# Will this change to a Trainium2 kernel pass its check?

The kernel runs 3 model parts in a row (f5, fnetb, gmlpl) on the 8 cores of one Trainium2 chip. It is written with Tile and Bass and kept as a source tree under src/, which a build step joins into one file. The check builds it, runs it in the instruction-level simulator with the race detector on, and compares the outputs with a reference. The source before the change passes.

## The change

~~~diff
--- a/src/fnetb/load.py
+++ b/src/fnetb/load.py
@@ -1,6 +1,5 @@
 from src.common import bias
 from src.common.ctx import ALU
-from src.common.pe import warm
 from src.fnetb.config import HALF, NORMS, W_COS, W_DOWN, W_SIN, W_UP
 def fourier(k):
     W_COS.load(k, k.ins["fnetb_cos_d"])
@@ -27,7 +26,6 @@
     for i, name in enumerate(VECTORS[n]):
         ps = k.arena.bank("fb.spread", i)[:, 0, :HALF]
         nc.tensor.matmul(ps, lhsT=k["c.half"][:], rhs=k["fb.vec"][:, 5 * n + i, :], start=True, stop=True)
-        warm(k, 0.22, "fb.warm")
         if name.startswith("bdown"):
             nc.vector.tensor_tensor(out=k["fb.bb"][:, n, :], in0=ps, in1=k[f"fb.b_a{n}"][:], op=ALU.add)
         elif i % 2:
--- a/src/fnetb/plan.py
+++ b/src/fnetb/plan.py
@@ -6,11 +6,11 @@
     Slot("fb.ct", (128, 512), BF16, "f5.attend", "f5.hand"),
     Slot("fb.cst", (128, 4, 128), BF16, "f5.down", "fb.mix1"),
     Slot("fb.vec", (2, 10, HALF), BF16, "f5.attend", "fb.down0"),
-    *[Slot(f"fb.{v}_{n}", (128, HALF), BF16, "f5.down", "fb.down1") for v in "gb" for n in NORMS],
+    *[Slot(f"fb.{v}_{n}", (128, HALF), BF16, "f5.proj", "fb.down1") for v in "gb" for n in NORMS],
     *W_UP[0].slots("f5.attend", "fb.up0"),
     *W_DOWN[0].slots("f5.proj", "fb.down0"),
     *W_UP[1].slots("f5.up", "fb.up1", "fb.mix0", (1, 2)),
-    *W_DOWN[1].slots("fb.mix0", "fb.down1", "fb.mix1", (2, 3, 4, 5)),
+    *W_DOWN[1].slots("fb.mix0", "fb.down1", "fb.mix1", (4, 5)),
     *[Slot(f"fb.x{n}", (128, 4, 768), BF16, first, last) for n, first, last in ((0, "f5.attend", "g.out"), (1, "f5.hand", "fb.mix1"))],
     Slot("fb.own", (128, HALF), F32, "f5.hand", "fb.mix1"),
     Slot("fb.ab", (128, KD, 128), BF16, "fb.mix0", "fb.mix1"),
@@ -19,7 +19,7 @@
     Slot("fb.xg", (128, HALF), F32, "fb.mix0", "fb.down1"),
     Slot("fb.xa", (128, HALF), BF16, "fb.mix0", "fb.down1"),
     Slot("fb.res", (128, HALF), F32, "fb.mix0", "fb.down1"),
-    Slot("fb.bb", (128, 2, HALF), F32, "f5.down", "fb.down1"),
+    Slot("fb.bb", (128, 2, HALF), F32, "f5.proj", "fb.down1"),
     Slot("fb.x1T", (128, KD, OWN), BF16, "fb.mix0", "fb.up1"),
     Slot("fb.y1T", (128, KD, OWN), BF16, "f5.hand", "fb.up1"),
     Slot("fb.hidT", (128, KH, OWN), BF16, "fb.up0", "fb.down1"),
@@ -31,8 +31,8 @@
 ]
 BANKS = {
     "fb.cst": Banks((4,), 1, BF16),
-    "fb.spread": Banks((5, 6, 7)),
-    "fb.warm": Banks((3,)),
+    "fb.spread": Banks((2, 3, 7)),
+    "fb.warm": Banks((1,)),
     "fb.tokens": Banks((0, 1, 2, 3)),
     "fb.channels": Banks((4,)),
     "fb.moments": Banks((5,)),
--- a/src/gmlpl/config.py
+++ b/src/gmlpl/config.py
@@ -14,4 +14,7 @@
 }
 ROWS = {"g_a0": (0, 8), "b_a0": (8, 8), "g_s0": (16, 3), "b_s0": (19, 3), "b_in0": (22, 3)}
 N_ROWS = 25
+def column(k, name, i):
+    at = ROWS[name][0] + i
+    return k["g.cols"][:, at : at + 1]
 
--- a/src/gmlpl/inner.py
+++ b/src/gmlpl/inner.py
@@ -2,11 +2,8 @@
 from src.common.ctx import ACT, ALU
 from src.common.norm import center, moments, rstd
 from src.common.pe import accumulate, transpose, warm
-from src.gmlpl.config import CH, KC, KD, ROWS, W_U, W_V
+from src.gmlpl.config import CH, KC, KD, W_U, W_V, column
 ORDER = (0, 6, 1, 7, 2, 3, 4, 5)
-def column(k, name, i):
-    at = ROWS[name][0] + i
-    return k["g.cols"][:, at : at + 1]
 def norm(k):
     nc, x, xn = k.nc, k["g.x"], k["g.xn"]
     banks = [k.arena.bank("g.xT", b)[:, 0, :].rearrange("p (c t) -> p c t", t=256) for b in range(3)]
--- a/src/gmlpl/load.py
+++ b/src/gmlpl/load.py
@@ -11,8 +11,7 @@
         vec = ins[f"gmlpl_{name}"]
         load_rows(k, k["g.rows"], [(row, own(pid, vec, 0) if name == "b_in0" else vec[:])], pool)
     pool.dma_start(out=k["g.wp"][:], in_=ins["gmlpl_w_pos0"].rearrange("(j p) s -> p j s", p=128))
-    pool.dma_start(out=k["g.smallb"][:, 0:CH], in_=ins["gmlpl_b_s0"][:].unsqueeze(0))
-    pool.dma_start(out=k["g.smallb"][:, 512:768], in_=ins["gmlpl_b_pos0"].rearrange("t one -> one t"))
+    bias.load(k, "g.pos", 0, 2048, ins["gmlpl_b_pos0"].rearrange("t one -> (t one)"), pool)
 def biases(k):
     pool = k.nc.gpsimd
     bias.load(k, "g.v", 3, 0, own(k.pid["pool"], k.ins["gmlpl_b_in0"], H), pool)
--- a/src/gmlpl/outer.py
+++ b/src/gmlpl/outer.py
@@ -3,8 +3,7 @@
 from src.common.ctx import ALU
 from src.common.norm import center, rstd
 from src.common.pe import accumulate, warm
-from src.gmlpl.config import KC, W_OUT
-from src.gmlpl.inner import column
+from src.gmlpl.config import KC, W_OUT, column
 def gate(k):
     nc, st = k.nc, k["g.stat"]
     for j in range(2):
--- a/src/gmlpl/plan.py
+++ b/src/gmlpl/plan.py
@@ -4,14 +4,13 @@
     *W_U.slots("fb.down1", "g.in"),
     *W_V.slots("fb.mix1", "g.in"),
     *W_OUT.slots("fb.down1", "g.out"),
-    Slot("g.rows", (32, 128), BF16, "f5.proj", "fb.mix1"),
-    Slot("g.cols", (128, N_ROWS), F32, "fb.down0", "g.out"),
-    Slot("g.wp", (128, 2, 256), BF16, "f5.proj", "fb.mix1"),
-    Slot("g.wpT", (128, 2, 256), BF16, "fb.down0", "g.out"),
-    Slot("g.small", (1, 1024), F32, "fb.down1", "g.out"),
-    Slot("g.smallb", (1, 1024), BF16, "f5.proj", "g.out"),
-    Slot("g.ones", (128, 1), BF16, "fb.down0", "g.out"),
-    Slot("g.add", (128, KC, 256), F32, "fb.down0", "g.out"),
+    Slot("g.rows", (32, 128), BF16, "f5.attend", "f5.hand"),
+    Slot("g.cols", (128, N_ROWS), F32, "f5.hand", "g.out"),
+    Slot("g.wp", (128, 2, 256), BF16, "f5.attend", "f5.hand"),
+    Slot("g.wpT", (128, 2, 256), BF16, "f5.hand", "g.out"),
+    Slot("g.ones", (128, 128), BF16, "f5.hand", "f5.hand"),
+    Slot("g.pos", (128, 256), F32, "f5.hand", "f5.hand"),
+    Slot("g.add", (128, KC, 256), F32, "f5.hand", "g.out"),
     Slot("g.x", (128, 2, 768), BF16, "fb.down0", "g.out"),
     Slot("g.x8", (128, 2, 1024), BF16, "g.in", "g.out"),
     Slot("g.stat", (128, 2, 32), F32, "g.in", "g.out"),
@@ -32,8 +31,7 @@
 BANKS = {
     "g.wpT": Banks((6,), 1, BF16),
     "g.cols": Banks((7,)),
-    "g.row": Banks((6,)),
-    "g.add": Banks((0, 1, 7)),
+    "g.add": Banks((0, 6)),
     "g.xT": Banks((0, 1, 2), 1, BF16),
     "g.warm": Banks((5,)),
     "g.v": Banks((3, 4)),
--- a/src/gmlpl/position.py
+++ b/src/gmlpl/position.py
@@ -1,7 +1,8 @@
+from src.common import bias
 from src.common.ctx import ALU
-from src.common.pe import transpose
+from src.common.pe import accumulate, transpose
 from src.common.rows import columns
-from src.gmlpl.config import CH, KC, N_ROWS
+from src.gmlpl.config import KC, N_ROWS, column
 def mask(k):
     wp = k["g.wp"]
     k.nc.gpsimd.affine_select(
@@ -16,18 +17,13 @@
             transpose(k, ps[:, s, 128 * t : 128 * t + 128], wp[:, t, 128 * s : 128 * s + 128])
     nc.vector.tensor_copy(out=wpT[:], in_=ps)
 def added(k):
-    nc, small, raw = k.nc, k["g.small"], k["g.smallb"]
+    nc, rows, pos = k.nc, k.arena.bank("g.add", 0)[:, 0, :256], k.arena.bank("g.add", 1)[:, 0, :256]
     nc.vector.memset(k["g.ones"][:], 1.0)
-    ps = k.arena.bank("g.row")
-    for s in range(2):
-        nc.tensor.matmul(ps[0:1, 0, :256], lhsT=k["g.ones"][:], rhs=k["g.wpT"][:, s, :], start=s == 0, stop=s == 1)
-    nc.vector.tensor_copy(out=small[:, 768:1024], in_=ps[0:1, 0, :256])
-    nc.vector.tensor_copy(out=small[:, 0:CH], in_=raw[:, 0:CH])
-    nc.vector.tensor_copy(out=small[:, 512:768], in_=raw[:, 512:768])
-    ones = k["c.idf"][0:1, 0:1].broadcast_to([1, 128])
+    accumulate(k, rows, [(k["g.ones"][:], k["g.wpT"][:, s, :]) for s in range(2)])
+    accumulate(k, pos, [bias.pair(k, "g.pos", 128, 0, 256)])
+    nc.scalar.copy(out=k["g.pos"][:], in_=pos)
     for m in range(KC):
-        ps = k.arena.bank("g.add", m)
-        nc.tensor.matmul(ps[:, 0, :256], lhsT=small[:, 128 * m : 128 * m + 128], rhs=small[:, 768:1024], start=True, stop=False)
-        nc.tensor.matmul(ps[:, 0, :256], lhsT=ones, rhs=small[:, 512:768], start=False, stop=True)
-        nc.vector.tensor_copy(out=k["g.add"][:, m, :], in_=ps[:, 0, :256])
+        nc.vector.scalar_tensor_tensor(
+            out=k["g.add"][:, m, :], in0=rows, scalar=column(k, "b_s0", m), in1=k["g.pos"][:], op0=ALU.mult, op1=ALU.add
+        )
 
--- a/src/schedule.py
+++ b/src/schedule.py
@@ -42,26 +42,29 @@
     g_load.biases(k)
     fb_load.rows(k)
     fb_load.vectors(k)
+    g_load.small(k)
     fb_load.fourier(k)
     fb_load.up(k, 0, (0, 1))
     attend.run(k)
     k.stream.pause(k.exchange.last)
     fb_load.up(k, 0, (2,))
     fb_load.down(k, 0)
-    k.exchange.ready(*(k[name][:] for name in ("f5.g2T", "f5.take", "fb.x0", "f5.side", "f5.low")), sends=6)
+    k.exchange.ready(*(k[name][:] for name in ("f5.g2T", "f5.take", "fb.x0")), sends=5)
+    position.mask(k)
     proj.gate(k, 0)
+    fb_load.spread(k, 0)
     proj.run(k)
-    g_load.small(k)
-    position.mask(k)
     ffn.run(k)
     k.stream.pause(arrived=k["f5.g2T"][0:1, 0, 0:1])
     fb_load.up(k, 1, (0,))
     fb_hand.enter(k)
-    hand.send(k)
     k.stream.pause(arrived=k["fb.x0"][0:1, 0, 0:1])
-    k.exchange.ready(k["fb.y1T"][:], k["fb.take"][:], k["fb.x1"][:], sends=4)
+    k.exchange.ready(*(k[name][:] for name in ("fb.y1T", "fb.take", "f5.side", "f5.low", "fb.x1")), sends=5)
     fb_mix.prepare(k)
-    fb_load.spread(k, 0)
+    fb_load.spread(k, 1)
+    position.prepare(k)
+    position.added(k)
+    warm(k, 1.2, "fb.warm")
 def fnetb(k):
     for n in range(2):
         fb_mix.run(k, n)
@@ -69,38 +72,39 @@
             fb_load.up(k, 1, (1, 2))
             fb_load.down(k, 1, (0, 1))
         else:
-            fb_load.down(k, 1, (2, 3, 4, 5))
+            fb_load.down(k, 1, (4, 5))
             g_load.half(k, "v")
         fb_norm.run(k, f"a{n}", k["fb.xa"][:], k["fb.res"][:], k["fb.bb"][:, n, :])
         fb_ffn.enter(k)
         k.stream.pause(arrived=k["fb.y1T"][0:1, 0, 0:1])
-        hand.store(k) if n else hand.store_next(k)
+        if n:
+            hand.store_next(k)
+        else:
+            fb_load.down(k, 1, (2, 3))
         fb_ffn.run(k, n)
         if n == 0:
+            hand.send(k)
             fb_norm.run(k, "b0", k["fb.x2"][:], k["fb.own"][:], k["fb.b_b0"][:])
             fb_hand.again(k)
             k.stream.pause(arrived=k["fb.x1"][0:1, 0, 0:1])
             k.exchange.ready(*(k[name][:] for name in TAIL), sends=8)
-            position.prepare(k)
-            fb_load.spread(k, 1)
-            warm(k, 2.2, "fb.warm")
+            warm(k, 3.0, "fb.warm")
         else:
             fb_norm.run(k, "b1", k["fb.x2"][:])
             fb_hand.leave(k)
             k.stream.pause(arrived=k["g.x"][0:1, 0, 0:1])
             g_load.half(k, "u")
             g_load.out(k)
-            position.added(k)
-            warm(k, 1.5, "g.warm")
+            warm(k, 0.6, "g.warm")
 def gmlpl(k):
     inner.norm(k)
     inner.gate_half(k)
     fb_hand.send(k)
     k.stream.pause(arrived=k["g.bns"][0:1, 0, 0, 0:1].bitcast(BF16))
     fb_hand.store(k)
+    hand.store(k)
     outer.residual(k)
     inner.other_half(k)
-    warm(k, 3.0, "g.warm2")
     outer.gate(k)
     outer.project(k)
     outer.finish(k)
~~~

## Review

The diff moves tile lifetimes, PSUM banks, exchange.ready counts and DMA order. The first question is which files src/ holds and where the arena, exchange and stream are written.

~~~text
$ wc -l src/*
    1 src/NAME
  206 src/build.py
   75 src/common/arena.py
   14 src/common/bias.py
   46 src/common/consts.py
   25 src/common/ctx.py
   66 src/common/exchange.py
   18 src/common/norm.py
    4 src/common/order.py
   13 src/common/pe.py
   26 src/common/pipeline.py
    8 src/common/rows.py
   20 src/common/stream.py
   18 src/common/tables.py
   27 src/common/weights.py
   15 src/f5/angles.py
  119 src/f5/attend.py
   25 src/f5/config.py
   55 src/f5/ffn.py
   50 src/f5/front.py
   10 src/f5/hand.py
   31 src/f5/load.py
   28 src/f5/mod.py
   27 src/f5/norm1.py
   82 src/f5/plan.py
   35 src/f5/proj.py
   56 src/f5/qkv.py
   13 src/fnetb/config.py
   55 src/fnetb/ffn.py
   25 src/fnetb/hand.py
   36 src/fnetb/load.py
   30 src/fnetb/mix.py
   25 src/fnetb/norm.py
   44 src/fnetb/plan.py
   16 src/gmlpl/config.py
   47 src/gmlpl/inner.py
   25 src/gmlpl/load.py
   48 src/gmlpl/outer.py
   46 src/gmlpl/plan.py
   32 src/gmlpl/position.py
   11 src/main.py
  106 src/schedule.py
 1659 total
~~~

The list of files named src/common/exchange.py as 66 lines. How does exchange.py use the sends argument that the change sets from 6 to 5 and from 4 to 5?

~~~text
$ cat -n src/common/exchange.py | sed -n '1,66p'
1	import concourse.bass as bass
2	from concourse import mybir
3	from concourse.replica_groups import CoreAddress, get_dma_mask_from_physical, logical_to_physical_core_id
4	from src.common.ctx import CORES
5	from src.common.order import until
6	ALL = [list(range(CORES))]
7	ROOT = 0
8	def rank_of(arm):
9	    return arm.logical % CORES
10	def route(arm, rank):
11	    target = logical_to_physical_core_id(arm.logical - rank_of(arm) + rank, arm.node_id_4)
12	    at = CoreAddress.from_physical(target)
13	    return dict(pid=at.pnc, routing_id=at.rid, dma_engine_mask=get_dma_mask_from_physical(arm.pa.phys, target))
14	class Exchange:
15	    def __init__(self, tc):
16	        self.tc, self.block, self.cc, self.sent, self.last = tc, None, None, 0, None
17	    def ready(self, *outs, sends=1):
18	        self.block = self.tc.collective(replica_groups=ALL, shared_outs=list(outs), sems=sends)
19	        self.cc, self.sent = self.block.__enter__(), 0
20	    def _send(self, parts, how, sizes, behind=None):
21	        got, inc = self.cc.sems[self.sent], 0
22	        for out, mine, pattern in parts:
23	            inc += self.cc.remote_dma_broadcast_einops(out, mine, remote_sem=got, sizes=sizes, **{how: pattern})
24	            if behind is not None:
25	                until(self, self.cc.last_trigger.ins, behind)
26	        self.last = self.cc.last_trigger
27	        self.cc.wait_inc(got, inc, acquire=[out for out, _, _ in parts])
28	        self._next()
29	    def _next(self):
30	        self.sent += 1
31	        if self.sent == len(self.cc.sems):
32	            self.block.__exit__(None, None, None)
33	    def gather(self, parts, behind=None, **sizes):
34	        self._send(parts, "repeat", sizes, behind)
35	    def arms(self, *engines):
36	        for arm in self.tc.SwitchCoreId([getattr(mybir.EngineType, e) for e in engines], n=128):
37	            yield arm, rank_of(arm)
38	    def to_partner(self, parts):
39	        got = self.cc.sems[self.sent]
40	        for arm, rank in self.arms("Pool"):
41	            how = route(arm, rank ^ 1)
42	            assert how["dma_engine_mask"] == 0xFFFF
43	            to = dict(rid=how["routing_id"], pnc=how["pid"], write_sem=got.sem)
44	            pieces = [([bass.Src(mine)], [bass.Dst(out, **to)]) for out, mine in parts]
45	            self.cc.remote_dma_fused([bass.RemoteDMATransfer(dma_engine_mask=0xFFFF, pieces=pieces)])
46	        self.cc.wait_inc(got, 16, acquire=[out for out, _ in parts])
47	        self._next()
48	    def to_root(self, outs, parts, own=True):
49	        got = self.cc.sems[self.sent]
50	        for arm, rank in self.arms("Pool"):
51	            how = route(arm, ROOT)
52	            if own or rank != ROOT:
53	                to = dict(rid=how["routing_id"], pnc=how["pid"], write_sem=got.sem)
54	                pieces = [([bass.Src(mine)], [bass.Dst(view(rank), **to)]) for view, mine in parts]
55	                self.cc.remote_dma_fused([bass.RemoteDMATransfer(dma_engine_mask=how["dma_engine_mask"], pieces=pieces)])
56	            if rank == ROOT:
57	                base, node = arm.logical - rank, arm.node_id_4
58	                cores = [logical_to_physical_core_id(base + r, node) for r in range(CORES) if own or r != ROOT]
59	                self.cc.wait_inc(got, sum(get_dma_mask_from_physical(c, arm.pa.phys).bit_count() for c in cores), acquire=list(outs))
60	        self._next()
61	    def store(self, parts):
62	        for _, rank in self.arms("SP"):
63	            for out, in_ in parts if rank == ROOT else ():
64	                self.tc.nc.sync.dma_start(out=out, in_=in_)
65	    def scatter(self, parts, **sizes):
66	        self._send(parts, "rearrange", sizes)
~~~

exchange.py closes the collective block when sent equals the sends count. Until which stages does src/f5/plan.py keep f5.side and f5.low, and which slots and banks overlap the moved stages?

~~~text
$ cat -n src/f5/plan.py | sed -n '1,80p'
1	from src.common.arena import BF16, F32, Banks, Slot
2	from src.f5.config import HALF, KD, KH, OWN, T, TILES, W_DOWN, W_MOD, W_O, W_UP
3	SLOTS = [
4	    Slot("f5.cond", (KD, 128), BF16, "start", "f5.front"),
5	    Slot("f5.urows", (KH, 128), BF16, "f5.attend", "f5.proj"),
6	    Slot("f5.bup", (128, KH), F32, "f5.proj", "f5.down"),
7	    Slot("f5.ccols", (128, KD), F32, "start", "f5.front"),
8	    Slot("f5.rows", (64, 128), BF16, "start", "f5.front"),
9	    Slot("f5.cols", (128, 64), F32, "f5.front", "f5.qkv"),
10	    *W_MOD.slots("start", "f5.front"),
11	    *[Slot(f"f5.x{q}", (128, 1024), BF16, "start", "f5.front") for q in range(TILES)],
12	    Slot("f5.wqkv", (128, 3, KD, 128), BF16, "start", "f5.qkv"),
13	    Slot("f5.cs", (128, 2, TILES, 32), BF16, "start", "f5.front"),
14	    Slot("f5.own", (OWN, 1024), BF16, "f5.attend", "f5.proj"),
15	    *W_O.slots("f5.qkv", "f5.proj"),
16	    *W_UP.slots("f5.qkv", "f5.up"),
17	    *W_DOWN.slots("f5.qkv", "f5.down"),
18	    Slot("f5.silu", (128, 3, KD), F32, "f5.front", "f5.front"),
19	    Slot("f5.silub", (128, KD), BF16, "f5.front", "f5.front"),
20	    Slot("f5.modrow", (1, 768), F32, "f5.front", "f5.front"),
21	    Slot("f5.modrows", (48, 128), F32, "start", "f5.front"),
22	    Slot("f5.mod", (128, 48), F32, "f5.front", "f5.down"),
23	    Slot("f5.scale", (128, 2, KD), F32, "f5.front", "f5.up"),
24	    Slot("f5.shiftb", (128, KD), BF16, "f5.front", "f5.qkv"),
25	    Slot("f5.gate", (OWN, 2, 1024), F32, "f5.proj", "f5.down"),
26	    Slot("f5.two", (128, 2, 2, KD), BF16, "f5.qkv", "f5.proj"),
27	    Slot("f5.stat", (128, TILES, 24), F32, "f5.front", "f5.front"),
28	    Slot("f5.xn", (128, 3, 1024), BF16, "f5.front", "f5.front"),
29	    Slot("f5.hT", (128, KD, T), BF16, "f5.front", "f5.attend"),
30	    Slot("f5.spread", (128, TILES, 2, 128), BF16, "f5.front", "f5.front"),
31	    Slot("f5.cosT", (128, 2, T), BF16, "f5.front", "f5.qkv"),
32	    Slot("f5.wf", (128, 3, KD, 128), BF16, "f5.qkv", "f5.attend"),
33	    Slot("f5.bqkv", (128, 3), F32, "f5.qkv", "f5.attend"),
34	    Slot("f5.bv", (128, 2), BF16, "f5.qkv", "f5.attend"),
35	    Slot("f5.raw", (128, 2, T), BF16, "f5.qkv", "f5.qkv"),
36	    Slot("f5.rot", (128, 2, 2, HALF), BF16, "f5.qkv", "f5.qkv"),
37	    Slot("f5.q0", (128, T), BF16, "start", "f5.attend"),
38	    Slot("f5.q1", (128, T), BF16, "start", "f5.attend"),
39	    Slot("f5.k0", (128, T), BF16, "start", "f5.attend"),
40	    Slot("f5.k1", (128, T), BF16, "start", "f5.attend"),
41	    Slot("f5.v", (128, TILES, 3, 64), BF16, "start", "f5.attend"),
42	    Slot("f5.max", (128, 4, 3, 2), F32, "f5.attend", "f5.attend"),
43	    Slot("f5.maxb", (128, 4, 3), BF16, "f5.attend", "f5.attend"),
44	    Slot("f5.p0", (128, TILES, HALF), BF16, "f5.attend", "f5.attend"),
45	    Slot("f5.p1", (128, TILES, HALF), BF16, "f5.attend", "f5.attend"),
46	    Slot("f5.sum", (128, T), F32, "f5.attend", "f5.attend"),
47	    Slot("f5.mix", (128, T), BF16, "f5.attend", "f5.proj"),
48	    Slot("f5.all", (128, 8, OWN), BF16, "f5.front", "f5.proj"),
49	    Slot("f5.t", (OWN, 1024), F32, "f5.proj", "f5.down"),
50	    Slot("f5.xa", (OWN, 1024), F32, "f5.proj", "f5.down"),
51	    Slot("f5.stat2", (OWN, 24), F32, "f5.proj", "f5.up"),
52	    Slot("f5.xn2", (OWN, 1024), BF16, "f5.proj", "f5.up"),
53	    Slot("f5.h2T", (128, KD, OWN), BF16, "f5.up", "f5.up"),
54	    Slot("f5.g2T", (128, KD, OWN), BF16, "f5.attend", "f5.up"),
55	    Slot("f5.hidT", (128, KH, OWN), BF16, "f5.up", "f5.down"),
56	    Slot("f5.hidU", (128, KH, OWN), BF16, "f5.up", "f5.down"),
57	    Slot("f5.give", (OWN, 1024), BF16, "f5.down", "f5.down"),
58	    Slot("f5.take", (OWN, 1024), BF16, "f5.attend", "f5.down"),
59	    Slot("f5.y", (OWN, 1024), BF16, "f5.down", "g.in"),
60	    Slot("f5.side", (128, 4, 256), BF16, "f5.attend", "g.out"),
61	    Slot("f5.low", (128, 2, 1024), BF16, "f5.attend", "g.out"),
62	]
63	BANKS = {
64	    "f5.mod": Banks((0,), 2),
65	    "f5.cols": Banks((2,)),
66	    "f5.flip": Banks((3, 4, 5), 1, BF16),
67	    "f5.warm": Banks((1,)),
68	    "f5.ring": Banks(tuple(range(1, 5))),
69	    "f5.angle": Banks((6, 7)),
70	    "f5.fold": Banks((7,)),
71	    "f5.warm2": Banks((0,)),
72	    "f5.small": Banks((0, 1)),
73	    "f5.acc": Banks((2, 3)),
74	    "f5.wide": Banks((4, 6), 2),
75	    "f5.gate": Banks((0, 1, 3, 7)),
76	    "f5.bup": Banks((2,)),
77	    "f5.proj": Banks((4, 5, 6)),
78	    "f5.h2T": Banks((1, 2), 1, BF16),
79	    "f5.hid": Banks((0, 1, 2, 3)),
80	    "f5.theirs": Banks((6, 7)),
~~~

f5.side and f5.low live to g.out in src/f5/plan.py lines 60 and 61. What exactly does hand.send send and in which parts?

~~~text
$ cat -n src/f5/hand.py | sed -n '1,10p'
1	def store_next(k):
2	    k.exchange.store([(k.outs[0].rearrange("(j p) c -> p j c", p=128)[:, 2:6, 0:768], k["fb.x0"][:])])
3	def send(k):
4	    y, side, low = k["f5.y"], k["f5.side"], k["f5.low"]
5	    parts = [(lambda r, j=j: side[16 * r : 16 * r + 16, j, :], y[16 * j : 16 * j + 16, 768:1024]) for j in range(4)]
6	    parts += [(lambda r, j=j: low[16 * r : 16 * r + 16, j, :], y[64 + 16 * j : 80 + 16 * j, :]) for j in range(2)]
7	    k.exchange.to_root([side[:], low[:]], parts)
8	def store(k):
9	    out = k.outs[0].rearrange("(j p) c -> p j c", p=128)
10	    k.exchange.store([(out[:, 2:6, 768:1024], k["f5.side"][:]), (out[:, 0:2, :], k["f5.low"][:])])
~~~

hand.send reads f5.y, named in src/f5/hand.py line 4. How many exchanges does src/f5/ffn.py make, and where is f5.y written?

~~~text
$ cat -n src/f5/ffn.py | sed -n '1,55p'
1	from src.common import bias
2	from src.common.ctx import ACT, ALU
3	from src.common.norm import center, rstd
4	from src.common.pe import accumulate, transpose, warm
5	from src.f5.config import KD, KH, OWN, SHIFT2, W_DOWN, W_UP
6	from src.f5.proj import gate, gated
7	CUTS = ((0, 384), (384, 512), (512, 768), (768, 1024))
8	def norm(k):
9	    nc, x, xn, st = k.nc, k["f5.xa"], k["f5.xn2"], k["f5.stat2"]
10	    nc.vector.bn_aggr(out=st[:, 20:22], in_=st[:, 0:18].rearrange("p (c s) -> p c s", s=6))
11	    rstd(k, st[:, 22:23], st[:, 21:22], k["c.eps"][:OWN, 0:1], ACT.Gelu_apprx_tanh)
12	    gate(k, 1)
13	    for half in range(2):
14	        cut = slice(512 * half, 512 * half + 512)
15	        center(k, xn[:, cut], x[:, cut], st[:, 20:21], st[:, 22:23])
16	    warm(k, 1.1, "f5.warm2")
17	    ps = [k.arena.bank("f5.h2T", b)[:, 0, :512].rearrange("p (k t) -> p k t", t=128) for b in range(2)]
18	    for t in range(KD):
19	        transpose(k, ps[t // 4][:, t % 4, :OWN], xn[:, 128 * t : 128 * t + 128])
20	    warm(k, 1.0, "f5.warm2")
21	    for t in range(KD):
22	        src, out = ps[t // 4][:, t % 4, :OWN], k["f5.h2T"][:, t, :]
23	        scale, shift = k["f5.scale"][:, 1, t : t + 1], k["f5.mod"][:, KD * SHIFT2 + t : KD * SHIFT2 + t + 1]
24	        if t >= 5:
25	            nc.scalar.activation(out=out, in_=src, func=ACT.Identity, scale=scale, bias=shift)
26	        else:
27	            nc.vector.tensor_scalar(out=out, in0=src, scalar1=scale, scalar2=shift, op0=ALU.mult, op1=ALU.add)
28	def up(k, x, hid, m, turn):
29	    ps = k.arena.bank("f5.hid", turn)[:, 0, :OWN]
30	    accumulate(k, ps, [(W_UP.view(k, t, 128 * m, 128), x[:, t, :]) for t in range(KD)])
31	    k.tables.activate(hid[:, m, :], ps, ACT.Gelu_apprx_tanh, bias=k["f5.bup"][:, m : m + 1])
32	def down(k, ps, hid, n, more):
33	    pairs = [(hid[:, t, :], W_DOWN.view(k, t, 512 * n, 512)) for t in range(KH)]
34	    accumulate(k, ps, more[0] + pairs + more[1])
35	def run(k):
36	    norm(k)
37	    k.exchange.to_partner([(k["f5.g2T"][:], k["f5.h2T"][:])])
38	    for i, (x, hid) in enumerate((("f5.h2T", "f5.hidT"), ("f5.g2T", "f5.hidU"))):
39	        for m in range(KH):
40	            up(k, k[x], k[hid], m, KH * i + m)
41	    k.tables.swap(ACT.Sqrt)
42	    give, take, nc = k["f5.give"], k["f5.take"], k.nc
43	    for n in range(2):
44	        cut, ps = slice(512 * n, 512 * n + 512), k.arena.bank("f5.theirs", n)[:OWN, 0, :]
45	        down(k, ps, k["f5.hidU"], n, ([], []))
46	        nc.scalar.copy(out=give[:, 512 * n : 512 * n + 224], in_=ps[:, 0:224])
47	        nc.vector.tensor_copy(out=give[:, 512 * n + 224 : 512 * n + 512], in_=ps[:, 224:512])
48	        k.exchange.to_partner([(take[:, cut], give[:, cut])])
49	    sums = [k.arena.bank("f5.ours", n)[:OWN, 0, :] for n in range(2)]
50	    for n in range(2):
51	        cut = slice(512 * n, 512 * n + 512)
52	        down(k, sums[n], k["f5.hidT"], n, ([bias.pair(k, "f5.down", OWN, 512 * n, 512)], [(k["c.idb"][:OWN, :OWN], take[:, cut])]))
53	    for first, last in CUTS:
54	        bank, at = divmod(first, 512)
55	        gated(k, sums[bank][:, at : at + last - first], 1, slice(first, last), k["f5.xa"], k["f5.y"], k.nc.vector)
~~~

f5.y lives to g.in, so hand.send after fb_ffn.run(0) still finds it; ffn.py holds three to_partner sends. hand.send is one to_root over Pool. How does src/common/bias.py place rows, and which width does pair read for g.pos at row 0, column 2048?

~~~text
$ cat -n src/common/bias.py | sed -n '1,14p'
1	from src.common.arena import BF16, Slot
2	ROWS = {}
3	SLOTS = [Slot("c.bias", (128, 4096), BF16, "start", "end")]
4	def clear(k):
5	    k.nc.vector.memset(k["c.bias"][:], 0.0)
6	def load(k, name, row, at, vec, engine):
7	    ROWS[name] = (row, at)
8	    engine.dma_start(out=k["c.bias"][row : row + 1, at : at + vec.shape[0]], in_=vec.unsqueeze(0))
9	def column(k, name, tokens, first):
10	    row, at = ROWS[name]
11	    return k["c.bias"][:, at + first : at + first + 128], k["c.idb"][:, row : row + 1].broadcast_to([128, tokens])
12	def pair(k, name, tokens, first, count):
13	    row, at = ROWS[name]
14	    return k["c.idb"][:, row : row + 1].broadcast_to([128, tokens]), k["c.bias"][:, at + first : at + first + count]
~~~

The bias.py lines are the companion of this look. Which places in src/ load a bias row or read one by pair, and at which rows and columns, so that an overlap with g.pos at 2048 shows?

~~~text
$ grep -rnE 'bias\.(load|pair|clear)|to_partner|to_root|gather\(|scatter\(|exchange\.ready|exchange\.store' src
src/gmlpl/inner.py:38:        accumulate(k, ps, [bias.pair(k, "g.v", 128, 0, CH)] + pairs)
src/gmlpl/inner.py:41:    k.exchange.gather([(k["g.bns"][:], k["g.bn"][:], "R p j s -> S p j R s")])
src/gmlpl/load.py:18:    bias.load(k, "g.v", 3, 0, own(k.pid["pool"], k.ins["gmlpl_b_in0"], H), pool)
src/gmlpl/load.py:20:        bias.load(k, "g.out", 3, at, k.ins["gmlpl_b_out0"][:], pool)
src/gmlpl/outer.py:35:            k.exchange.scatter([(k["g.parts"][:, :, j, :], part[:, j, :], "R p (S c) -> S p R c")])
src/gmlpl/outer.py:43:    accumulate(k, ps, [bias.pair(k, "g.out", 128, 0, 256)] + [(k["c.idb"][:], k["g.parts"][:, r, :, :]) for r in range(8)])
src/gmlpl/outer.py:47:    k.exchange.to_root([out[:]], parts, own=False)
src/gmlpl/outer.py:48:    k.exchange.store([(k.outs[2].rearrange("(j p) c -> p j c", p=128), out[:])])
src/schedule.py:34:    k.exchange.ready(k["f5.modrows"][:])
src/schedule.py:35:    bias.clear(k)
src/schedule.py:51:    k.exchange.ready(*(k[name][:] for name in ("f5.g2T", "f5.take", "fb.x0", "f5.side", "f5.low")), sends=6)
src/schedule.py:62:    k.exchange.ready(k["fb.y1T"][:], k["fb.take"][:], k["fb.x1"][:], sends=4)
src/schedule.py:83:            k.exchange.ready(*(k[name][:] for name in TAIL), sends=8)
src/common/exchange.py:33:    def gather(self, parts, behind=None, **sizes):
src/common/exchange.py:38:    def to_partner(self, parts):
src/common/exchange.py:48:    def to_root(self, outs, parts, own=True):
src/common/exchange.py:65:    def scatter(self, parts, **sizes):
src/fnetb/hand.py:6:        k.exchange.gather([(k["fb.x0"][:, :, cut], y[0:64, cut], BY_TOKEN)], i=16)
src/fnetb/hand.py:12:        k.exchange.gather([(out, k["fb.x2"][64 * h : 64 * h + 64, :], BY_TOKEN)], i=16)
src/fnetb/hand.py:15:    k.exchange.gather([(k["g.x"][:, :, 384 * h : 384 * h + 384], x2[64 * h + 32 : 64 * h + 64, :], BY_TOKEN) for h in range(2)], i=16)
src/fnetb/hand.py:22:    k.exchange.to_root([out[:]], parts)
src/fnetb/hand.py:25:    k.exchange.store([(out[:, 2:4, :], k["g.x"][:]), (out[:, 0:2, :], k["fb.out"][:])])
src/fnetb/ffn.py:12:    k.exchange.to_partner([(k["fb.y1T"][:], k["fb.x1T"][:])])
src/fnetb/ffn.py:51:    k.exchange.to_partner([(k["fb.take"][:], give[:])])
src/fnetb/load.py:19:        bias.load(k, f"fb.up{n}", 1 + n, 0, k.ins[f"fnetb_b_m{n}up"][:], k.nc.gpsimd)
src/f5/proj.py:31:        accumulate(k, ps, [bias.pair(k, "f5.o", OWN, first, count)] + pairs)
src/f5/hand.py:2:    k.exchange.store([(k.outs[0].rearrange("(j p) c -> p j c", p=128)[:, 2:6, 0:768], k["fb.x0"][:])])
src/f5/hand.py:7:    k.exchange.to_root([side[:], low[:]], parts)
src/f5/hand.py:10:    k.exchange.store([(out[:, 2:6, 768:1024], k["f5.side"][:]), (out[:, 0:2, :], k["f5.low"][:])])
src/f5/front.py:30:    k.exchange.ready(k["f5.all"][:])
src/f5/mod.py:21:    k.exchange.gather([(k["f5.modrows"][:], k["f5.modrow"][:], "R p (i c) -> S (R i p) c")], i=6)
src/f5/ffn.py:37:    k.exchange.to_partner([(k["f5.g2T"][:], k["f5.h2T"][:])])
src/f5/ffn.py:48:        k.exchange.to_partner([(take[:, cut], give[:, cut])])
src/f5/ffn.py:52:        down(k, sums[n], k["f5.hidT"], n, ([bias.pair(k, "f5.down", OWN, 512 * n, 512)], [(k["c.idb"][:OWN, :OWN], take[:, cut])]))
src/f5/attend.py:119:    k.exchange.scatter([(k["f5.all"][:], k["f5.mix"][:], "R p (S t) -> S p R t")])
src/f5/load.py:30:    bias.load(k, "f5.o", 0, 0, k.ins["f5_b_o"][:], pool)
src/f5/load.py:31:    bias.load(k, "f5.down", 0, 1024, k.ins["f5_b_down"][:], pool)
~~~

The grep on bias and exchange calls stands beside this look. What does src/fnetb/hand.py send in enter, again, leave and send, and do the counts add to five in both changed blocks?

~~~text
$ cat -n src/fnetb/hand.py | sed -n '1,25p'
1	BY_TOKEN = "R (j i) c -> S (R i) j c"
2	def enter(k):
3	    y = k["f5.y"]
4	    for h in range(2):
5	        cut = slice(384 * h, 384 * h + 384)
6	        k.exchange.gather([(k["fb.x0"][:, :, cut], y[0:64, cut], BY_TOKEN)], i=16)
7	    for h in range(2):
8	        k.nc.vector.tensor_copy(out=k["fb.own"][64 * h : 64 * h + 64, :], in_=y[0:64, 384 * h : 384 * h + 384])
9	def again(k):
10	    for h in range(2):
11	        out = k["fb.x1"][:, :, 384 * h : 384 * h + 384]
12	        k.exchange.gather([(out, k["fb.x2"][64 * h : 64 * h + 64, :], BY_TOKEN)], i=16)
13	def leave(k):
14	    x2 = k["fb.x2"]
15	    k.exchange.gather([(k["g.x"][:, :, 384 * h : 384 * h + 384], x2[64 * h + 32 : 64 * h + 64, :], BY_TOKEN) for h in range(2)], i=16)
16	def send(k):
17	    out, x2 = k["fb.out"], k["fb.x2"]
18	    parts = [
19	        (lambda r, j=j, h=h: out[16 * r : 16 * r + 16, j, 384 * h : 384 * h + 384], x2[64 * h + 16 * j : 64 * h + 16 * j + 16, :])
20	        for h in range(2) for j in range(2)
21	    ]
22	    k.exchange.to_root([out[:]], parts)
23	def store(k):
24	    out = k.outs[1].rearrange("(j p) c -> p j c", p=128)
25	    k.exchange.store([(out[:, 2:4, :], k["g.x"][:]), (out[:, 0:2, :], k["fb.out"][:])])
~~~

Bias row 0 holds f5.o at 0 and f5.down at 1024, so 2048 follows; block one has three partner sends plus two gathers, block two two partner sends, hand.send and two gathers, both five. What constants and weight tables does src/gmlpl/config.py hold, and is b_s0 in its ROWS as three columns shared by every core?

~~~text
$ cat -n src/gmlpl/config.py | sed -n '1,16p'
1	from src.common.weights import Matrix
2	T, D, H = 256, 1024, 3072
3	CH = H // 8
4	KD = D // 128
5	KC = CH // 128
6	W_U = Matrix("g.wu", KD, CH)
7	W_V = Matrix("g.wv", KD, CH)
8	W_OUT = Matrix("g.wout", KC, D)
9	SHARDS = {
10	    "gmlpl_g_s0": (("core_a", "core_b", "hbm"),),
11	    "gmlpl_b_s0": (("core_a", "core_b", "hbm"),),
12	    "gmlpl_w_out0": (("core_a", "core_b", "hbm"), None),
13	    "gmlpl_b_out0": (("core_a", "core_b", "hbm"),),
14	}
15	ROWS = {"g_a0": (0, 8), "b_a0": (8, 8), "g_s0": (16, 3), "b_s0": (19, 3), "b_in0": (22, 3)}
16	N_ROWS = 25
~~~

g_s0 and b_s0 are sharded and land in rows 16 and 19, three columns each, so column gives this core's slice. Where does the library define collective, wait_inc, remote readiness and tile_critical?

~~~text
$ grep -rnE 'def (collective|wait_inc|tile_critical|__exit__|_?acquire\w*|alloc_semaphore|free_semaphore|remote_dma_fused|SwitchCoreId|_?cc_\w+)|class \w*(Collective|Ready)' lib/concourse
(library or docs, not printed)
~~~

The grep pointed to collective at line 2266 of lib/concourse/tile.py. How does collective hand out and recycle its semaphores, and what does it demand of the shared outs and of open reads?

~~~text
$ cat -n lib/concourse/tile.py | sed -n '2266,2345p'
(library or docs, not printed)
~~~

The collective documentation is read beside this. What stands in src/fnetb/ffn.py, for the order of enter, take and the new place of hand.send?

~~~text
$ cat -n src/fnetb/ffn.py | sed -n '1,55p'
1	from src.common import bias
2	from src.common.ctx import ACT, ALU
3	from src.common.pe import accumulate, transpose
4	from src.fnetb.config import HALF, KD, KH, OWN, W_DOWN, W_UP
5	CUTS = ((0, 8), (8, KH))
6	def enter(k):
7	    tr = k.arena.bank("fb.x1T")[:, 0, :].rearrange("p (k t) -> p k t", t=128)
8	    for c in range(3):
9	        transpose(k, tr[:, c, :], k["fb.xa"][:, 128 * c : 128 * c + 128])
10	    out = k["fb.x1T"][:].rearrange("p (h c) t -> p h c t", h=2)
11	    k.nc.vector.tensor_copy(out=out, in_=tr[:, :3, :].rearrange("p c (h t) -> p h c t", h=2))
12	    k.exchange.to_partner([(k["fb.y1T"][:], k["fb.x1T"][:])])
13	def up(k, n, x, bank, cut):
14	    for m in range(*cut):
15	        out = bank[:, 0, OWN * (m - cut[0]) : OWN * (m - cut[0]) + OWN]
16	        pairs = [(W_UP[n].view(k, t, 128 * m, 128), x[:, t, :]) for t in range(KD)]
17	        last = accumulate(k, out, [bias.column(k, f"fb.up{n}", OWN, 128 * m)] + pairs)
18	    return last
19	def bend(k, hid, bank, cut):
20	    src = bank[:, 0, : OWN * (cut[1] - cut[0])].rearrange("p (m t) -> p m t", t=OWN)
21	    return k.tables.activate(hid[:, slice(*cut), :], src, ACT.Gelu_apprx_tanh)
22	def down(k, n, hid, bank, tiles, last=KH - 1):
23	    for t in tiles:
24	        for h in range(2):
25	            done = k.nc.tensor.matmul(
26	                bank[64 * h : 64 * h + 64, 0, :HALF], lhsT=hid[:, t, :], rhs=W_DOWN[n].view(k, t, HALF * h, HALF), start=t == 0, stop=t == last
27	            )
28	    return done
29	def theirs(k, n):
30	    pipe, banks, total = k.pipe, [k.arena.bank("fb.hid", 2 + i) for i in range(2)], k.arena.bank("fb.theirs")
31	    tiles = [k["fb.y1T"], k["fb.hidU"], k["c.idb"], k["c.bias"], *W_UP[n].tiles_of(k), *W_DOWN[n].tiles_of(k), *banks, total]
32	    with pipe.section(tiles):
33	        ready = []
34	        for bank, cut in zip(banks, CUTS):
35	            pipe.wait("act", pipe.mark("pe", up(k, n, k["fb.y1T"], bank, cut)))
36	            ready.append(pipe.mark("act", bend(k, k["fb.hidU"], bank, cut)))
37	        k.tables.swap(ACT.Sqrt)
38	        for mark, cut in zip(ready, CUTS):
39	            pipe.wait("pe", mark)
40	            last = down(k, n, k["fb.hidU"], total, range(*cut))
41	        pipe.mark("pe", last)
42	    return total
43	def run(k, n):
44	    for i, cut in enumerate(CUTS):
45	        bank = k.arena.bank("fb.hid", i)
46	        up(k, n, k["fb.x1T"], bank, cut)
47	        bend(k, k["fb.hidT"], bank, cut)
48	    total, give, nc = theirs(k, n), k["fb.give"], k.nc
49	    for copy, cut in ((nc.scalar.copy, slice(0, 160)), (nc.vector.tensor_copy, slice(160, HALF))):
50	        copy(out=give[:, cut], in_=total[:, 0, cut])
51	    k.exchange.to_partner([(k["fb.take"][:], give[:])])
52	    ours = k.arena.bank("fb.ours")
53	    down(k, n, k["fb.hidT"], ours, range(KH), last=None)
54	    nc.tensor.matmul(ours[:, 0, :HALF], lhsT=k["c.idb"][:], rhs=k["fb.take"][:], start=False, stop=True)
55	    nc.vector.tensor_tensor(out=k["fb.z"][:], in0=ours[:, 0, :HALF], in1=k["fb.res"][:], op=ALU.add)
~~~

to_root stays inside its block, between take and the two again gathers. The size of the collective ring and tile_critical were not read and stay open. Does the check bear out a pass?

## Verdict

1. Counts: the first changed block has three to_partner (f5/ffn.py 37, 48) and two gathers (fnetb/hand.py 6), five; the second has fnetb/ffn.py 12 and 51, hand.send and two gathers, five. exchange.py 31-32 closes each.
2. hand.send now follows fb_ffn.run(0). f5.y lives to g.in, f5.side and f5.low to g.out (f5/plan.py 59-61), so both late accesses are covered. The store reads tiles acquired at exchange.py 59. Semaphore reuse across the collective ring was not read, so it is open.
3. g.pos takes row 0 from 2048, behind f5.down from 1024 with 1024 columns.
4. g.add is b_s0 times row sum plus b_pos, as before; b_s0 is sharded to three columns.
5. The ring in step 2 weighs most and likely comes out clean.

Forecast: passes.

## The check

~~~text
tile_stack_f5_fnetb_gmlpl.py: 40 modules, 1488 lines
Relative error of output 0 in the simulator: 2.510e-03
Relative error of output 1 in the simulator: 4.022e-03
Relative error of output 2 in the simulator: 5.683e-03
1 passed
~~~

## What the pass rests on

The check passed with relative errors 2.510e-03, 4.022e-03 and 5.683e-03. The change now loads fb.wdown1 slots 2 and 3 before fb_ffn.run(0), and starts them at fb.mix0. What do the docs say of a tile placed at an offset that overlaps one still to be read?

~~~text
$ grep -rnE '[Oo]verlap.*(tile|slot)|offset=.*(tile|slot)|(released|release).*(last (use|access)|overlap)|waiting for tile slot' docs
(library or docs, not printed)
~~~

The docs are searched beside this. Does the library refuse or order a remote transfer whose destination is not among the shared_outs of its collective block?

~~~text
$ grep -rnE shared_outs lib/concourse/tile.py
(library or docs, not printed)
~~~

The docs point to docs/trainium-docs/programming-models/02-tile.md line 48 for overlapping tiles; tile.py near line 1160 asserts that a destination is a declared shared out. Does that assertion cover remote_dma_fused, the call of to_root, and does it have an exception?

~~~text
$ cat -n lib/concourse/tile.py | sed -n '1141,1180p'
(library or docs, not printed)
~~~

Lines 1160 to 1170 of tile.py check each destination that has both a pnc and an ap against the declared shared_outs, and name the first one missing. The transfer of hand.send, built in to_root, passes a pnc at exchange.py line 53. Does the moved send rest on its two buffers being declared with the second block?

hand.send moved from the first block to the second, and the patch takes f5.side and f5.low off the ready call of the second. Without that declaration the transfers built in to_root go to tensors outside shared_outs, so the assertion at lines 1164 to 1170 of tile.py should refuse the kernel at the build. The count of five sends stays right.

~~~diff
--- a/src/schedule.py
+++ b/src/schedule.py
@@ -59,7 +59,7 @@
     fb_load.up(k, 1, (0,))
     fb_hand.enter(k)
     k.stream.pause(arrived=k["fb.x0"][0:1, 0, 0:1])
-    k.exchange.ready(*(k[name][:] for name in ("fb.y1T", "fb.take", "f5.side", "f5.low", "fb.x1")), sends=5)
+    k.exchange.ready(*(k[name][:] for name in ("fb.y1T", "fb.take", "fb.x1")), sends=5)
     fb_mix.prepare(k)
     fb_load.spread(k, 1)
     position.prepare(k)
~~~

Refused at the build: an AssertionError from remote_dma_fused, reached through hand.send and to_root, saying that the f5_side tensor is not a declared shared_outs AP. No core runs.

~~~text
tile_stack_f5_fnetb_gmlpl.py: 40 modules, 1488 lines
src/main.py:11: in tile_stack_f5_fnetb_gmlpl_kernel
src/schedule.py:29: in schedule__run
src/schedule.py:86: in schedule__fnetb
src/f5/hand.py:7: in f5_hand__send
src/common/exchange.py:55: in to_root
E   AssertionError: tc.collective: f5_side_2530 is not a declared shared_outs AP
1 failed
~~~

## Why

The change moves hand.send in src/schedule.py behind fb_ffn.run(0), into the block that also declares fb.y1T, fb.take and fb.x1. It moves f5.side and f5.low into that block's ready call and sets both counts to five, the number of sends in each block. src/f5/plan.py keeps f5.y to g.in and the two buffers to g.out. The changed kernel passed. The one break took f5.side and f5.low off that ready call, and the build stopped in to_root, at src/common/exchange.py:55, with an AssertionError on the f5_side tensor. This bears out the declaration alone; the runs do not isolate the new banks, tile lifetimes, weight loads or semaphore reuse. In these runs, hand.send held where its block declared f5.side and f5.low, and failed where it declared neither.

Read before the verdict: src/common/exchange.py:1-66, src/f5/plan.py:1-80, src/f5/hand.py:1-10, src/f5/ffn.py:1-55, src/common/bias.py:1-14, src/fnetb/hand.py:1-25, src/gmlpl/config.py:1-16, lib/concourse/tile.py:2266-2345, src/fnetb/ffn.py:1-55.
